# Will this change to a Trainium2 kernel pass its check?

The kernel runs 3 model parts in a row (fnetb, mingru, cerebras) on the 8 cores of one Trainium2 chip. It is written with Tile and Bass and kept as a source tree under src/, which a build step joins into one file. The check builds it, runs it in the instruction-level simulator with the race detector on, and compares the outputs with a reference. The source before the change passes.

## The change

~~~diff
--- a/src/cerebras/dense.py
+++ b/src/cerebras/dense.py
@@ -45,6 +45,7 @@
         to, bank = out[:, 384 * b : 384 * b + 384], c.bank[b]
         tick.by(eng.tensor_copy(to, bank[:, 0:384]) if b % 2 else eng.copy(to, bank[:, 0:384]))
         c.holds(tick, out, bank)
+    wait(c.POOL, *c.links.sent.now)
     wait(c.POOL, *c.act.now)
     wait(c.POOL, *c.dve.now)
     c.links.deal(c.links.shares, c.mem["came"][:], out[:])
--- a/src/cerebras/heads.py
+++ b/src/cerebras/heads.py
@@ -1,14 +1,13 @@
 from concourse import mybir
 from src.common import ring
 from src.common.ready import nudge
-from src.common.tick import wait, waits
+from src.common.tick import wait
 from src.cerebras.config import Q_BIAS
 IDENTITY = mybir.ActivationFunctionType.Identity
 def of_head(ap, i):
     return ap.rearrange("p (b h) -> p h b", h=3)[:, i]
 def query(core, ready):
     c, mem, order = core, core.mem, list(ready)
-    waits(c.PE, c.second_read)
     w = c.stream.use(*(f"cq{k}" for k in range(3)))
     for i in range(3):
         for k in order:
--- a/src/cerebras/mix.py
+++ b/src/cerebras/mix.py
@@ -1,23 +1,25 @@
 from src.common.tick import wait, waits
-def new(core, spread, valued):
+def new(core, spread):
     c, mem = core, core.mem
     wait(c.PE, c.dve, spread)
-    wait(c.PE, c.act, valued)
+    wait(c.PE, c.act, c.valued)
     for i in range(3):
         to = c.bank[1][:, 0:192].rearrange("p (b h) -> p h b", h=3)[:, i]
         ins = c.PE.matmul(to, lhsT=mem["new_v"][:, 128 * i : 128 * i + 128], rhs=mem["spread"][:, i, :], start=False, stop=i == 2, skip_group_check=True)
     return ins
-def cached(core, ready, add_new):
+def whole(core, ready, spread, receive):
     c, mem, out = core, core.mem, core.bank[1]
     order = [(i, half) for half in (0, 1) for i in (0, 1, 2)] + [(i, half) for i in range(3, 16) for half in (0, 1)]
     for i, half in order:
+        if (i, half) == (10, 0):
+            receive()
         wait(c.PE, c.dve, ready[half])
         waits(c.PE, c.stream.placed[f"value{i}"])
         for q in range(3 * i, 3 * i + 3):
             for s in (2 * half, 2 * half + 1):
                 lhsT, rhs = mem["values"][:, q, 128 * s : 128 * s + 128], mem["weights_t"][:, s, 4 * q : 4 * q + 4]
                 c.PE.matmul(out[:, 4 * q : 4 * q + 4], lhsT=lhsT, rhs=rhs, start=q == s == 0, stop=False, skip_group_check=True)
-    ins = add_new()
+    ins = new(c, spread)
     c.marks["mixed"] = c.pe, c.pe.by(ins)
     wait(c.DVE, *c.pe.now)
     v = c.dve.by(c.DVE.tensor_copy(mem["mix_t"][:], out[:, 0:192]))
--- a/src/cerebras/out.py
+++ b/src/cerebras/out.py
@@ -7,7 +7,7 @@
     wait(c.PE, c.pool, c.sliced)
     c.PE.matmul(out, lhsT=mem["ident"][:], rhs=mem["x_slice"][:], start=True, stop=False)
     c.PE.matmul(out, lhsT=mem["ones"][:], rhs=mem["o_bias"][:], start=False, stop=False)
-    warm(c, 40)
+    warm(c, 12)
     wait(c.PE, *c.links.mix.now)
     for head in range(12):
         g, i = divmod(head, 3)
--- a/src/cerebras/pair.py
+++ b/src/cerebras/pair.py
@@ -11,7 +11,6 @@
     wait(c.DVE, c.pe, k)
     piece = c.bank[3][:, 0:384].rearrange("p (i t) -> p i t", i=3)[:, :, 64:128]
     v = c.dve.by(c.DVE.tensor_copy(mem["k_out"][:].rearrange("p (i t) -> p i t", i=3), piece))
-    wait(c.POOL, *c.links.pair[4].now)
     wait(c.POOL, c.dve, v)
     c.links.to_pair(c.links.keys, c.links.sent, mem["k_in"][:], mem["k_out"][:])
     c.holds(c.dve, mem["k_out"], c.bank[3])
@@ -46,5 +45,5 @@
     ring.done(c, 4, c.act)
     c.holds(c.pe, *c.names("ident", "v_in"), c.bank[4])
     c.holds(c.act, mem["new_v"])
-    return c.act.n
+    c.valued = c.act.n
 
--- a/src/cerebras/plan.py
+++ b/src/cerebras/plan.py
@@ -4,8 +4,8 @@
     "quarter": ("const", 6624, (128, 192), BF),
     "flipped_keys": ("keys", 0, (128, 192, 128), BF), "values": ("values", 0, (128, 48, 512), BF),
     "row_in": ("act", 16896, (128, 768), BF), "rows_in": ("act", 23040, (128, 768), BF), "stat_in": ("act", 39584, (128, 8), F32),
-    "h_half": ("act", 6144, (128, 6, 128), BF), "gained": ("act", 7680, (128, 384), F32), "k_out": ("act", 9216, (128, 192), BF),
-    "k_in": ("act", 9600, (128, 192), BF), "v_out": ("act", 9984, (128, 384), BF), "v_in": ("act", 10752, (64, 384), BF),
+    "h_half": ("act", 10240, (128, 6, 128), BF), "gained": ("act", 1536, (128, 384), F32), "k_out": ("act", 11776, (128, 192), BF),
+    "k_in": ("act", 18432, (128, 192), BF), "v_out": ("act", 23040, (128, 384), BF), "v_in": ("act", 21696, (64, 384), BF),
     "all_mix": ("act", 26112, (128, 8, 192), BF),
     "all_x": ("act", 18432, (128, 8, 102), F32), "x_sent": ("act", 29600, (128, 102), F32), "h_t": ("act", 3072, (128, 12, 64), BF), "q_t": ("act", 4608, (128, 192), BF),
     "k_t": ("act", 4992, (128, 192), BF), "qk": ("act", 5376, (128, 192), F32), "new_v": ("act", 36608, (64, 384), BF),
--- a/src/common/shared.py
+++ b/src/common/shared.py
@@ -4,7 +4,7 @@
     "send": ("act", 12288, (128, 768), BF), "rows": ("act", 13824, (128, 768), BF), "keep": ("act", 15360, (128, 768), BF),
     **{f"recv{e}": ("act", 16896 + 1536 * e, (128, 768), BF) for e in range(4)},
     "stat": ("act", 39424, (128, 8), F32), "raw": ("act", 39456, (128, 12), F32), "spare": ("act", 39520, (128, 8), F32),
-    "recv4": ("act", 19968, (128, 768), BF), "own": ("act", 38528, (128, 2, 128), BF),
+    "recv4": ("act", 33120, (128, 768), BF), "own": ("act", 38528, (128, 2, 128), BF),
     "square_sums": ("act", 39552, (128, 2), F32), "diag": ("act", 13824, (128, 128), BF),
 }
 
--- a/src/plan.py
+++ b/src/plan.py
@@ -28,8 +28,8 @@
     rows.insert(rows.index(down[3]), lambda: core.stream.keep(DEEP))
     deep, shallow = (lambda: core.stream.keep(DEEP)), (lambda: core.stream.keep(DEPTH))
     rows += [*gates[1:3], shallow, *gates[3:], *keys(2, 4), *y, *o, *keys(4, 7), deep, *gated[:2], *early(0, 2), *keys(7, 10), *gated[2:], shallow]
-    rows += [*gated_down, *early(2, 4), deep, *early(4, 8), *keys(10, 14), shallow, *keys(14, 16), *later(8, 12), ("block sent",), *heads[:2], ("rows sent",)]
-    rows += [*heads[2:], *later(12, 16), *dense[:4]]
-    rows += [("mixed",), lambda: core.stream.cut_at(SHORT), *dense[4:7], ("summed",), *dense[7:9], lambda: core.stream.cut_at(RUN), *dense[9:]]
+    rows += [*keys(10, 14), *gated_down, deep, *early(2, 8), shallow, *keys(14, 16), *later(8, 12), ("block sent",), *heads[:2], ("rows sent",)]
+    rows += [*heads[2:], *later(12, 16), *dense[:7]]
+    rows += [("mixed",), lambda: core.stream.cut_at(SHORT), *dense[7:9], ("summed",), lambda: core.stream.cut_at(RUN), *dense[9:]]
     core.stream.list(rows)
 
--- a/src/schedule.py
+++ b/src/schedule.py
@@ -137,19 +137,20 @@
     summed = sums.receive(c, 3)
     rows = c.mem["rows"]
     a, d = sums.copy(c, 0, rows, [n for _, n in summed])
-    c.second = blocks.product(c, 1, counts)
+    c.gated = counts
     wait(c.POOL, *c.links.cast.now)
     wait(c.POOL, c.act, a)
     wait(c.POOL, c.dve, d)
     row_in, stat_in = c.mem["row_in"], c.mem["stat_in"][:, 0:4]
     own, other = (lambda t: lambda r: t[64 * (r % 2) : 64 * (r % 2) + 64]), (lambda t: lambda r: t[64 - 64 * (r % 2) : 128 - 64 * (r % 2)])
-    c.marks["rows sent"] = c.pool, c.links.fan_out(c.links.rows, (row_in[0:64], own(rows[:])))
+    c.links.fan_out(c.links.rows, (row_in[0:64], own(rows[:])))
+    c.marks["rows sent"] = c.pool, c.links.fan_out(c.links.others, (row_in[64:128], other(rows[:])))
     c.stream.pump()
     counted = norm.stats(c, [rows[:, 0:384], rows[:, 384:768]], cerebras.EPS, True, [(c.act, a), (c.dve, d)], quick=True)
     wait(c.POOL, *counted[1])
     stat = c.mem["stat"][:, 0:4]
-    v = c.links.fan_out(c.links.stats, (stat_in[0:64], own(stat)), await_=(c.links.rows, c.links.stats))
-    c.links.fan_out(c.links.others, (row_in[64:128], other(rows[:])), (stat_in[64:128], other(stat)))
+    c.links.fan_out(c.links.stats, (stat_in[0:64], own(stat)))
+    v = c.links.fan_out(c.links.others, (stat_in[64:128], other(stat)), await_=(c.links.rows, c.links.stats))
     c.holds(c.pool, *c.names("rows", "row_in", "stat", "stat_in"))
     c.holds(c.dve, rows)
     return v
@@ -166,8 +167,6 @@
     assert c.keys.n == BANKS
     c.stream.pump()
     normalized = intake.normalize(c, [(c.pool, arrived)], slice(0, 64))
-    a, d = sums.send(c, 4, c.second)
-    c.second_read = [(c.act, a), (c.dve, d)]
     warm(c, 24)
     ready = intake.flip(c, normalized)
     normalized = intake.normalize(c, [c.links.others.now], slice(64, 128))
@@ -177,9 +176,8 @@
     preload(c, F.Exp)
     scores.cached(c, c.keys, q, 0, 48)
     k = heads.key(c, half)
+    pair.send_key(c, k)
     residual(c)
-    pair.send_key(c, k)
-    blocks.second(c)
     scores.cached(c, c.keys, q, 48, 160)
     multiplied = scores.multiply(c, q, pair.receive_key(c))
     scored = scores.cached(c, c.keys, q, 160, 192)
@@ -189,12 +187,15 @@
     shared = lambda: pair.send_value(c, heads.value(c))
     d, a, spread = weights.rows(c, scored, new, shared)
     ready = weights.columns(c, d, a)
-    mixed = mix.cached(c, ready, lambda: mix.new(c, spread, pair.receive_value(c)))
+    mixed = mix.whole(c, ready, spread, lambda: pair.receive_value(c))
     preload(c, F.Sqrt)
     mix.exchange(c, mixed)
     c.stream.pump()
+    a, d = sums.send(c, 4, blocks.product(c, 1, c.gated))
+    c.second_read = [(c.act, a), (c.dve, d)]
 def dense_part(c):
     output.exchange(c, output.project(c))
+    blocks.second(c)
     c.stream.pump()
     c.holds(c.pool, *c.parts[0])
     wait(c.POOL, *c.dve.now)
~~~

## Review

No result has been printed yet; the change moves act tiles, reorders the streamed weights, delays blocks.product(1) and blocks.second, and drops two waits. Which files and lines of src/ touch the second product, second_read, the links and the sent mark?

~~~text
$ grep -rnE 'second|links\.(sent|pair|keys|others|rows|stats|cast|shares|mix)|def (to_pair|fan_out|deal|holds|warm)' src
src/schedule.py:140:    c.second = blocks.product(c, 1, counts)
src/schedule.py:141:    wait(c.POOL, *c.links.cast.now)
src/schedule.py:146:    c.marks["rows sent"] = c.pool, c.links.fan_out(c.links.rows, (row_in[0:64], own(rows[:])))
src/schedule.py:151:    v = c.links.fan_out(c.links.stats, (stat_in[0:64], own(stat)), await_=(c.links.rows, c.links.stats))
src/schedule.py:152:    c.links.fan_out(c.links.others, (row_in[64:128], other(rows[:])), (stat_in[64:128], other(stat)))
src/schedule.py:158:    wait(c.POOL, *c.links.others.now)
src/schedule.py:169:    a, d = sums.send(c, 4, c.second)
src/schedule.py:170:    c.second_read = [(c.act, a), (c.dve, d)]
src/schedule.py:173:    normalized = intake.normalize(c, [c.links.others.now], slice(64, 128))
src/schedule.py:182:    blocks.second(c)
src/common/sums.py:24:        wait(eng, *c.links.sent.now)
src/common/sums.py:28:    c.sum_sent = c.pool, c.links.to_pair(c.links.pair[e], c.links.sent, into[:], out[:])
src/common/sums.py:33:    wait(c.PE, *c.links.pair[e].now)
src/common/core.py:29:    def holds(self, tick, *tensors):
src/common/held.py:9:        self.second = {n: held(eng, (1 - half) * n, n) for n in (6, 12)}
src/common/exchange.py:30:    def to_pair(self, arrived, read, theirs, mine):
src/common/exchange.py:45:    def deal(self, arrived, theirs, mine):
src/common/exchange.py:69:    def fan_out(self, arrived, *pieces, await_=()):
src/common/ready.py:2:def warm(core, n):
src/plan.py:19:    later = lambda a, b: cerebras.values(ins, values, a, b, "values, second half")
src/mingru/trail.py:23:    c.free["values, second half"] = [c.dve.now]
src/mingru/blocks.py:23:def second(core):
src/mingru/blocks.py:25:    wait(c.DVE, *c.links.pair[4].now)
src/mingru/blocks.py:26:    waits(c.DVE, c.second_read)
src/mingru/carry.py:6:    return flat[:, bass.ds(places.first[width], width)], flat[:, bass.ds(places.second[width], width)]
src/mingru/carry.py:9:    first, second = in_order(c, c.mem["last"], 12)
src/mingru/carry.py:12:    v = c.dve.by(V.tensor_tensor(two(step[:]), two(first), second[:, 6:12].unsqueeze(1).broadcast_to([128, 2, 6]), op=A.mult))
src/mingru/carry.py:14:    v = c.dve.by(V.tensor_tensor(step[:, 0:6], step[:, 0:6], second[:, 0:6], op=A.add))
src/mingru/carry.py:52:    first, second = in_order(c, c.mem["carry"], 6)
src/mingru/carry.py:55:    v = c.dve.by(V.tensor_tensor(second, entering, ends[:, 6:12], op=A.mult))
src/mingru/carry.py:57:    v = c.dve.by(V.tensor_tensor(second, second, ends[:, 0:6], op=A.add))
src/cerebras/mix.py:29:    waits(c.POOL, [c.links.sent.now, c.links.lent.now])
src/cerebras/mix.py:32:    c.links.gather(c.links.mix, mem["all_mix"][:], mem["mix_t"][:], settle=False)
src/cerebras/dense.py:50:    c.links.deal(c.links.shares, c.mem["came"][:], out[:])
src/cerebras/dense.py:57:    wait(c.PE, *c.links.shares.now)
src/cerebras/heads.py:11:    waits(c.PE, c.second_read)
src/cerebras/out.py:11:    wait(c.PE, *c.links.mix.now)
src/cerebras/pair.py:14:    wait(c.POOL, *c.links.pair[4].now)
src/cerebras/pair.py:16:    c.links.to_pair(c.links.keys, c.links.sent, mem["k_in"][:], mem["k_out"][:])
src/cerebras/pair.py:21:    wait(c.PE, *c.links.keys.now)
(41 lines in all)
~~~

The grep shows the second product in use in src/schedule.py, with second_read waited on by heads.query and blocks.second. How do the remaining lines of src/schedule.py order attention and the dense part?

~~~text
$ cat -n src/schedule.py | sed -n '162,240p'
162	def attention(c, arrived):
163	    mem = c.mem
164	    c.stream.pump()
165	    c.keys.flip("adadadada")
166	    assert c.keys.n == BANKS
167	    c.stream.pump()
168	    normalized = intake.normalize(c, [(c.pool, arrived)], slice(0, 64))
169	    a, d = sums.send(c, 4, c.second)
170	    c.second_read = [(c.act, a), (c.dve, d)]
171	    warm(c, 24)
172	    ready = intake.flip(c, normalized)
173	    normalized = intake.normalize(c, [c.links.others.now], slice(64, 128))
174	    warm(c, 6)
175	    q = heads.query(c, ready)
176	    half = intake.flip_others(c, normalized)
177	    preload(c, F.Exp)
178	    scores.cached(c, c.keys, q, 0, 48)
179	    k = heads.key(c, half)
180	    residual(c)
181	    pair.send_key(c, k)
182	    blocks.second(c)
183	    scores.cached(c, c.keys, q, 48, 160)
184	    multiplied = scores.multiply(c, q, pair.receive_key(c))
185	    scored = scores.cached(c, c.keys, q, 160, 192)
186	    new = scores.new(c, multiplied)
187	    c.stream.pump()
188	    scored = scores.copy(c, scored)
189	    shared = lambda: pair.send_value(c, heads.value(c))
190	    d, a, spread = weights.rows(c, scored, new, shared)
191	    ready = weights.columns(c, d, a)
192	    mixed = mix.cached(c, ready, lambda: mix.new(c, spread, pair.receive_value(c)))
193	    preload(c, F.Sqrt)
194	    mix.exchange(c, mixed)
195	    c.stream.pump()
196	def dense_part(c):
197	    output.exchange(c, output.project(c))
198	    c.stream.pump()
199	    c.holds(c.pool, *c.parts[0])
200	    wait(c.POOL, *c.dve.now)
201	    send_rows(c, 1, lambda r: c.mem["keep" if r % 2 else "rows"][:])
202	    warm(c, 90)
203	    ready = widen.flip(c, widen.normalize(c))
204	    preload(c, F.Gelu_apprx_tanh)
205	    warm(c, 12)
206	    dense.exchange(c, dense.shares(c, ready))
207	    c.holds(c.pool, *c.parts[1])
208	    warm(c, 30)
209	    last.finish(c, dense.total(c), c.third)
~~~

The grep shows blocks.second waiting on links.pair[4] and second_read. Which banks, weights and tiles do the functions of src/mingru/blocks.py read and write?

~~~text
$ cat -n src/mingru/blocks.py | sed -n '1,50p'
1	from concourse import bass, mybir
2	from src.common import sums
3	from src.common.tick import wait, waits
4	ADD = mybir.AluOpType.add
5	def mark_own(core):
6	    c, own, ident = core, core.mem["own"], core.mem["ident"]
7	    v = c.dve.by(c.DVE.memset(own[:], 0.0))
8	    wait(c.DVE, c.dve, v)
9	    c.dve.by(c.DVE.tensor_copy(own[:].rearrange("p b t -> p (b t)")[:, bass.ds(c.slots[0][0], 128)], ident[:]))
10	    c.holds(c.dve, own, ident)
11	def product(core, b, counts):
12	    c, mem = core, core.mem
13	    w, terms = c.stream.use(*(f"md{k}" for k in range(4))), []
14	    for f in range(8):
15	        rhs = lambda h, f=f: w[f // 2][:, f % 2, 384 * h : 384 * h + 384]
16	        terms.append((mem["hidden"][:, f, 128 * b : 128 * b + 128], rhs, (c.dve, counts[f // 2, 1])))
17	    terms.append((mem["own"][:, b, :], lambda h: mem["keep"][:, 384 * h : 384 * h + 384], c.owned))
18	    done = sums.product(c, b, terms)
19	    c.holds(c.pe, *c.names("hidden", "own", "keep"))
20	    if b:
21	        c.stream.free(*(f"md{k}" for k in range(4)))
22	    return done
23	def second(core):
24	    c, mem = core, core.mem
25	    wait(c.DVE, *c.links.pair[4].now)
26	    waits(c.DVE, c.second_read)
27	    c.dve.by(c.DVE.tensor_tensor(mem["keep"][:], mem["send"][:], mem["recv4"][:], op=ADD))
28	    c.holds(c.dve, *c.names("keep", "send", "recv4"))
~~~

The grep shows sums.send waiting on links.sent and filling pair[e]. Which tiles and banks do send, receive and copy in src/common/sums.py use?

~~~text
$ cat -n src/common/sums.py | sed -n '1,70p'
1	from src.common.tick import wait
2	def product(core, s, terms):
3	    c, counts = core, []
4	    for h in (0, 1):
5	        for i, (lhsT, rhs, ready) in enumerate(terms):
6	            if ready:
7	                wait(c.PE, *ready)
8	            ins = c.PE.matmul(c.bank[2 * s + h][:, 0:384], lhsT=lhsT, rhs=rhs(h), start=i == 0, stop=i == len(terms) - 1)
9	        counts.append(c.pe.by(ins))
10	    c.holds(c.pe, c.bank[2 * s], c.bank[2 * s + 1])
11	    return counts
12	def copy(core, s, out, counts):
13	    c = core
14	    wait(c.ACT, c.pe, counts[0])
15	    a = c.act.by(c.ACT.copy(out[:, 0:384], c.bank[2 * s][:, 0:384]))
16	    wait(c.DVE, c.pe, counts[1])
17	    d = c.dve.by(c.DVE.tensor_copy(out[:, 384:768], c.bank[2 * s + 1][:, 0:384]))
18	    c.holds(c.act, out, c.bank[2 * s])
19	    c.holds(c.dve, out, c.bank[2 * s + 1])
20	    return a, d
21	def send(core, e, counts, s=1):
22	    c, out, into = core, core.mem["send"], core.mem[f"recv{e}"]
23	    for eng in (c.ACT, c.DVE):
24	        wait(eng, *c.links.sent.now)
25	    a, d = copy(c, s, out, counts)
26	    wait(c.POOL, c.act, a)
27	    wait(c.POOL, c.dve, d)
28	    c.sum_sent = c.pool, c.links.to_pair(c.links.pair[e], c.links.sent, into[:], out[:])
29	    c.holds(c.pool, into, out)
30	    return a, d
31	def receive(core, e):
32	    c, counts, came = core, [], core.mem[f"recv{e}"]
33	    wait(c.PE, *c.links.pair[e].now)
34	    for h in (0, 1):
35	        ins = c.PE.matmul(c.bank[h][:, 0:384], lhsT=c.mem["ident"][:], rhs=came[:, 384 * h : 384 * h + 384], start=False, stop=True, skip_group_check=True)
36	        counts.append((c.pe, c.pe.by(ins)))
37	    c.holds(c.pe, came, c.mem["ident"], c.bank[0], c.bank[1])
38	    return counts
39	def share(core, e, xt, ready):
40	    c = core
41	    for tick, n in ready:
42	        wait(c.POOL, tick, n)
43	    c.links.to_pair(c.links.shared[e], c.links.lent, xt[:, 1], xt[:, 0])
44	    c.holds(c.pool, xt)
45	    return [ready, [c.links.shared[e].now]]
~~~

The change gives recv4, h_half, gained, k_out, k_in, v_out and v_in new offsets in the act region. Which tiles of src/ lie in that region and at what offsets and shapes?

~~~text
$ grep -rnE '"act", [0-9]' src
src/common/shared.py:3:    "xt0": ("act", 0, (128, 2, 6, 128), BF), "xt1": ("act", 3072, (128, 2, 6, 128), BF), "hidden": ("act", 6144, (128, 12, 256), BF),
src/common/shared.py:4:    "send": ("act", 12288, (128, 768), BF), "rows": ("act", 13824, (128, 768), BF), "keep": ("act", 15360, (128, 768), BF),
src/common/shared.py:5:    **{f"recv{e}": ("act", 16896 + 1536 * e, (128, 768), BF) for e in range(4)},
src/common/shared.py:6:    "stat": ("act", 39424, (128, 8), F32), "raw": ("act", 39456, (128, 12), F32), "spare": ("act", 39520, (128, 8), F32),
src/common/shared.py:7:    "recv4": ("act", 19968, (128, 768), BF), "own": ("act", 38528, (128, 2, 128), BF),
src/common/shared.py:8:    "square_sums": ("act", 39552, (128, 2), F32), "diag": ("act", 13824, (128, 128), BF),
src/fnetb/plan.py:7:    "wide": ("values", LATER + 9216, (128, 768), F32), "gain_row": ("act", 23040, (1, 768), BF), "bias_row": ("act", 24576, (1, 768), BF),
src/mingru/plan.py:10:    "step_t": ("act", 35680, (12, 128), F32), "steps_t": ("act", 31584, (96, 2, 128), F32), "picked": ("act", 32608, (96, 128), F32), "opened": ("act", 3072, (128, 2, 256), BF),
src/cerebras/plan.py:6:    "row_in": ("act", 16896, (128, 768), BF), "rows_in": ("act", 23040, (128, 768), BF), "stat_in": ("act", 39584, (128, 8), F32),
src/cerebras/plan.py:7:    "h_half": ("act", 6144, (128, 6, 128), BF), "gained": ("act", 7680, (128, 384), F32), "k_out": ("act", 9216, (128, 192), BF),
src/cerebras/plan.py:8:    "k_in": ("act", 9600, (128, 192), BF), "v_out": ("act", 9984, (128, 384), BF), "v_in": ("act", 10752, (64, 384), BF),
src/cerebras/plan.py:9:    "all_mix": ("act", 26112, (128, 8, 192), BF),
src/cerebras/plan.py:10:    "all_x": ("act", 18432, (128, 8, 102), F32), "x_sent": ("act", 29600, (128, 102), F32), "h_t": ("act", 3072, (128, 12, 64), BF), "q_t": ("act", 4608, (128, 192), BF),
src/cerebras/plan.py:11:    "k_t": ("act", 4992, (128, 192), BF), "qk": ("act", 5376, (128, 192), F32), "new_v": ("act", 36608, (64, 384), BF),
src/cerebras/plan.py:12:    "spread": ("act", 37376, (64, 3, 64), BF), "scores": ("act", 0, (128, 192), F32), "weights": ("act", 768, (64, 384), BF),
src/cerebras/plan.py:13:    "fourfold": ("act", 23040, (64, 3, 4, 128), BF), "weights_t": ("act", 34656, (128, 4, 192), BF), "mix_t": ("act", 36192, (128, 192), BF),
src/cerebras/plan.py:14:    "x_own": ("act", 37760, (128, 192), F32), "end_bias": ("act", 30368, (1, 192), BF),
src/cerebras/plan.py:15:    "x_slice": ("act", 30752, (128, 192), BF), "peak": ("act", 31136, (64, 16), F32), "y_own": ("act", 31200, (128, 192), BF),
src/cerebras/plan.py:16:    "wide_rows": ("act", 31584, (128, 1536), BF), "h2_t": ("act", 0, (128, 12, 128), BF), "hidden3": ("act", 3072, (128, 6, 128), BF),
src/cerebras/plan.py:17:    "shares": ("act", 6144, (128, 1536), BF), "came": ("act", 9216, (128, 8, 192), BF),
~~~

The plan gives offsets in bytes, so v_out moves to 23040, where fourfold lies, and recv4 to 33120, inside wide_rows. Among the open hazards are v_out against fourfold, v_in against recv3, recv4 against wide_rows, and h_half against hidden. Which waits and banks does src/cerebras/pair.py use?

~~~text
$ cat -n src/cerebras/pair.py | sed -n '1,60p'
1	from src.common import ring
2	from src.common.tick import wait
3	from src.cerebras.config import K_BIAS
4	from src.cerebras.heads import of_head
5	from concourse import mybir
6	A = mybir.AluOpType
7	def own(bank):
8	    return bank[:, 0:384].rearrange("p (i t) -> p i t", i=3)[:, :, 0:64]
9	def send_key(core, k):
10	    c, mem = core, core.mem
11	    wait(c.DVE, c.pe, k)
12	    piece = c.bank[3][:, 0:384].rearrange("p (i t) -> p i t", i=3)[:, :, 64:128]
13	    v = c.dve.by(c.DVE.tensor_copy(mem["k_out"][:].rearrange("p (i t) -> p i t", i=3), piece))
14	    wait(c.POOL, *c.links.pair[4].now)
15	    wait(c.POOL, c.dve, v)
16	    c.links.to_pair(c.links.keys, c.links.sent, mem["k_in"][:], mem["k_out"][:])
17	    c.holds(c.dve, mem["k_out"], c.bank[3])
18	    c.holds(c.pool, *c.names("k_in", "k_out"))
19	def receive_key(core):
20	    c, mem = core, core.mem
21	    wait(c.PE, *c.links.keys.now)
22	    wait(c.PE, *c.dve.now)
23	    v = c.pe.by(c.PE.matmul(own(c.bank[3]), lhsT=mem["ident"][:], rhs=mem["k_in"][:].rearrange("p (i t) -> p i t", i=3), start=False, stop=True, skip_group_check=True))
24	    wait(c.DVE, c.pe, v)
25	    for i in range(3):
26	        ins = c.DVE.tensor_scalar(of_head(mem["k_t"][:], i), own(c.bank[3])[:, i, :], c.columns.col(K_BIAS, i), None, op0=A.add)
27	    c.holds(c.pe, *c.names("ident", "k_in"), c.bank[3])
28	    c.dve.by(ins)
29	    c.holds(c.dve, mem["k_t"], mem["cols"], c.bank[3])
30	    return c.dve.n
31	def send_value(core, v):
32	    c, mem = core, core.mem
33	    wait(c.ACT, c.pe, v)
34	    a = c.act.by(c.ACT.copy(mem["v_out"][64:128, :], c.bank[4][64:128, 0:384]))
35	    wait(c.POOL, c.act, a)
36	    c.links.to_pair(c.links.news, c.links.sent, mem["v_in"][:], mem["v_out"][64:128, :])
37	    c.holds(c.act, mem["v_out"], c.bank[4])
38	    c.holds(c.pool, *c.names("v_in", "v_out"))
39	def receive_value(core):
40	    c, mem, out = core, core.mem, core.bank[4][0:64, 0:384]
41	    wait(c.PE, *c.links.news.now)
42	    wait(c.PE, *c.act.now)
43	    v = c.pe.by(c.PE.matmul(out, lhsT=mem["ident"][0:64, 0:64], rhs=mem["v_in"][:], start=False, stop=True, skip_group_check=True))
44	    wait(c.ACT, c.pe, v)
45	    c.act.by(c.ACT.copy(mem["new_v"][:], out))
46	    ring.done(c, 4, c.act)
47	    c.holds(c.pe, *c.names("ident", "v_in"), c.bank[4])
48	    c.holds(c.act, mem["new_v"])
49	    return c.act.n
~~~

The schedule calls weights.rows and weights.columns, and fourfold after the change lies on v_out. The second product will overwrite banks 2 and 3 after the mix. What do the first 40 lines of src/cerebras/weights.py write and wait for?

~~~text
$ grep -rnE . src/cerebras/weights.py
1:from concourse import mybir
2:from src.common import softmax
3:from src.common.tick import wait
4:from src.cerebras.config import SCALE
5:A = mybir.AluOpType
6:COPY = mybir.ActivationFunctionType.Copy
7:def rows(core, scored, new, meanwhile):
8:    c, mem, peak = core, core.mem, core.mem["peak"]
9:    wait(c.PE, c.dve, scored)
10:    for i in range(3):
11:        lhsT = mem["scores"][:].rearrange("p (b h) -> p h b", h=3)[:, i]
12:        ins = c.PE.transpose(c.bank[3][0:64, 128 * i : 128 * i + 128], lhsT, mem["ident32"][:])
13:    v = c.pe.by(ins)
14:    ready = [(c.pe, v), (c.pe, new)]
15:    r = softmax.exponentials(c, c.bank[3][0:64, 0:384], c.bank[2][0:64, 0:3], mem["weights"], peak, ready, SCALE)
16:    meanwhile()
17:    wait(c.DVE, c.dve, r)
18:    wait(c.ACT, c.dve, r)
19:    out, source = mem["fourfold"], mem["weights"][:].rearrange("p (i s n) -> p i s n", i=3, s=4)
20:    for i in range(3):
21:        to = out[:, i].rearrange("p s (f n) -> p s f n", f=4)
22:        inp = source[:, i].unsqueeze(2).broadcast_to([64, 4, 4, 32])
23:        if i == 2:
24:            a = c.act.by(c.ACT.activation(to, inp, COPY, scale=peak[:, 6 + i : 7 + i]))
25:        else:
26:            d = c.dve.by(c.DVE.tensor_scalar(to, inp, peak[:, 6 + i : 7 + i], None, op0=A.mult))
27:    w = c.dve.by(c.DVE.tensor_tensor(peak[:, 12:15], peak[:, 9:12], peak[:, 6:9], op=A.mult))
28:    wait(c.DVE, c.dve, w)
29:    for i in range(3):
30:        s = c.dve.by(c.DVE.tensor_scalar(mem["spread"][:, i, :], mem["ident"][0:64, 0:64], peak[:, 12 + i : 13 + i], None, op0=A.mult))
31:    c.holds(c.pe, *c.names("scores", "ident32"), c.bank[3])
32:    c.holds(c.act, mem["weights"], peak, out, c.bank[3])
33:    c.holds(c.dve, mem["weights"], peak, out, *c.names("spread", "ident"), c.bank[2], c.bank[3])
34:    return d, a, s
35:def columns(core, d, a):
36:    c, mem, counts = core, core.mem, []
37:    wait(c.PE, c.dve, d)
38:    wait(c.PE, c.act, a)
39:    mask = mem["quarter"][:].unsqueeze(1).broadcast_to([128, 2, 192])
40:    for half, bank in enumerate((c.bank[0], c.bank[3])):
(50 lines in all)
~~~

v_out uses partitions 64 to 127 while fourfold has partitions 0 to 63; rows_in also lies at 23040, and gained and h_half moved. Which engines and waits do the first 40 lines of src/cerebras/intake.py use?

~~~text
$ grep -rnE . src/cerebras/intake.py
1:from concourse import bass, mybir
2:from src.common.flip import gained
3:from src.common.tick import wait, waits
4:from src.cerebras.config import BIAS, GAIN
5:A, IDENTITY = mybir.AluOpType, mybir.ActivationFunctionType.Identity
6:def normalize(core, arrived, at):
7:    c, (x, rows, st) = core, (t[at] for t in core.names("row_in", "rows_in", "stat_in"))
8:    for eng in (c.DVE, c.ACT):
9:        waits(eng, arrived)
10:    a = c.act.by(c.ACT.activation(rows[:, 512:768], x[:, 512:768], IDENTITY, bias=st[:, 3:4], scale=st[:, 2:3]))
11:    d = c.dve.by(c.DVE.tensor_scalar(rows[:, 0:512], x[:, 0:512], st[:, 0:1], st[:, 2:3], op0=A.subtract, op1=A.mult))
12:    for tick in (c.dve, c.act):
13:        c.holds(tick, *c.names("row_in", "rows_in", "stat_in"))
14:    return d, a
15:def flip(core, counts):
16:    c, mem, ready = core, core.mem, {}
17:    wait(c.PE, c.dve, counts[0])
18:    wait(c.PE, c.act, counts[1])
19:    flipped = []
20:    for h in (0, 1):
21:        for i in range(3):
22:            at = 128 * (3 * h + i)
23:            ins = c.PE.matmul(c.bank[h][:, 64 * i : 64 * i + 64], lhsT=mem["rows_in"][0:64, at : at + 128], rhs=mem["ident"][0:64, 0:64], start=True, stop=True)
24:        flipped.append(c.pe.by(ins))
25:    for h, eng, tick in ((0, c.DVE, c.dve), (1, c.ACT, c.act)):
26:        wait(eng, c.pe, flipped[h])
27:        for i in range(3):
28:            for j in (3 * h + i, 6 + 3 * h + i):
29:                ins = gained(c, h, mem["h_t"][:, j, :], c.bank[h][:, 64 * i : 64 * i + 64], c.columns.col(GAIN, j), c.columns.col(BIAS, j))
30:                ready[j] = (tick, tick.by(ins))
31:        c.holds(tick, mem["h_t"], c.bank[h], mem["cols"])
32:    c.holds(c.pe, *c.names("rows_in", "ident"), c.bank[0], c.bank[1])
33:    return {j: ready[j] for i in range(3) for j in (i, 6 + i, 3 + i, 9 + i)}
34:def flip_others(core, counts):
35:    c, mem, out, bank = core, core.mem, core.mem["h_half"], core.bank[0][:, 0:384].rearrange("p (i t) -> p i t", i=6)
36:    wait(c.PE, c.dve, counts[0])
37:    wait(c.PE, c.act, counts[1])
38:    for i in range(6):
39:        ins = c.PE.matmul(bank[:, i, :], lhsT=mem["rows_in"][64:128, 128 * i : 128 * i + 128], rhs=mem["ident"][64:128, 64:128], start=True, stop=True)
40:    v = c.pe.by(ins)
(51 lines in all)
~~~

The keep tile written by blocks.second is later sent by send_rows, and out.project now comes before it. Which tiles, banks and waits does src/cerebras/out.py use?

~~~text
$ grep -rnE . src/cerebras/out.py
1:from src.common.arena import BF
2:from src.common.ready import warm
3:from src.common.tick import wait
4:def project(core):
5:    c, mem, out = core, core.mem, core.bank[0][:, 0:192]
6:    w = c.stream.use("co")
7:    wait(c.PE, c.pool, c.sliced)
8:    c.PE.matmul(out, lhsT=mem["ident"][:], rhs=mem["x_slice"][:], start=True, stop=False)
9:    c.PE.matmul(out, lhsT=mem["ones"][:], rhs=mem["o_bias"][:], start=False, stop=False)
10:    warm(c, 40)
11:    wait(c.PE, *c.links.mix.now)
12:    for head in range(12):
13:        g, i = divmod(head, 3)
14:        lhsT = mem["all_mix"][:, 2 * g : 2 * g + 2, :].rearrange("p r (b h) -> p h (r b)", h=3)[:, i]
15:        ins = c.PE.matmul(out, lhsT=lhsT, rhs=w[:, head, :], start=False, stop=head == 11)
16:    v = c.pe.by(ins)
17:    c.stream.free("co")
18:    c.holds(c.pe, *c.names("ident", "x_slice", "ones", "o_bias", "all_mix"), c.bank[0])
19:    return v
20:def exchange(core, summed):
21:    c, mem, x = core, core.mem, core.mem["x_sent"]
22:    out = c.bank[0][:, 0:192]
23:    wait(c.DVE, c.pe, summed)
24:    c.DVE.tensor_copy(x[:, 0:96].bitcast(BF), out)
25:    v = c.dve.by(c.DVE.bn_stats(x[:, 96:102], out))
26:    c.marks["summed"] = c.dve, v
27:    c.dve.by(c.DVE.tensor_copy(mem["x_own"][:], out))
28:    wait(c.POOL, c.dve, v)
29:    c.links.gather(c.links.x, mem["all_x"][:], x[:])
30:    c.holds(c.dve, x, mem["x_own"], c.bank[0])
31:    c.holds(c.pool, x, mem["all_x"])
~~~

The wide_rows tile covers 31584 to 34656, and recv4 after the change lies at 33120 to 34656 inside it. Which lines of src/cerebras/widen.py write wide_rows, and which wait before that write?

~~~text
$ grep -rnE . src/cerebras/widen.py
1:from src.common import norm
2:from src.common.arena import BF
3:from src.common.flip import gained
4:from src.common.tick import wait
5:from src.cerebras.config import EPS, MLP_BIAS, MLP_GAIN
6:def normalize(core):
7:    c, mem, x, rows = core, core.mem, core.mem["all_x"], core.mem["wide_rows"]
8:    for eng in (c.DVE, c.ACT):
9:        wait(eng, *c.links.x.now)
10:    ready = norm.aggregate(c, x[:, :, 96:102], EPS, True, quick=True)
11:    wait(c.ACT, *ready[1])
12:    wait(c.DVE, *ready[0])
13:    ready = []
14:    for j, (scale, tick) in enumerate([(norm.on_dve, c.dve)] * 3 + [(norm.on_act, c.act)]):
15:        to = rows[:, 384 * j : 384 * j + 384].rearrange("p (r d) -> p r d", r=2)
16:        ready.append((tick, scale(c, to, x[:, 2 * j : 2 * j + 2, 0:96].bitcast(BF), True)))
17:    for tick in (c.dve, c.act):
18:        c.holds(tick, x, rows, mem["stat"])
19:    return ready
20:def flip(core, ready):
21:    c, mem, flipped, came = core, core.mem, {}, {}
22:    for j in (0, 3, 1, 2):
23:        wait(c.PE, *ready[j])
24:        for i in range(3):
25:            at = 384 * j + 128 * i
26:            ins = c.PE.matmul(c.bank[j][:, 128 * i : 128 * i + 128], lhsT=mem["wide_rows"][:, at : at + 128], rhs=mem["ident"][:], start=True, stop=True)
27:        flipped[j] = c.pe.by(ins)
28:    for j in (0, 3, 1, 2):
29:        eng, tick = (c.ACT, c.act) if j >= 2 else (c.DVE, c.dve)
30:        wait(eng, c.pe, flipped[j])
31:        for i in range(3):
32:            k = 3 * j + i
33:            ins = gained(c, j >= 2, mem["h2_t"][:, k, :], c.bank[j][:, 128 * i : 128 * i + 128], c.columns.col(MLP_GAIN, k), c.columns.col(MLP_BIAS, k))
34:            came[k] = (tick, tick.by(ins))
35:        c.holds(tick, mem["h2_t"], mem["cols"], c.bank[j])
36:    c.holds(c.pe, *c.names("wide_rows", "ident"), *c.bank[0:4])
37:    return {k: came[k] for pair in zip((9, 10, 11, 6, 7, 8), range(6)) for k in pair}
~~~

The widen lines make ACT write bytes 33888 to 34656 of wide_rows, inside moved recv4, after ready[1] of norm.aggregate. On which engine does norm.aggregate in src/common/norm.py start to compute that ready[1]?

~~~text
$ grep -rnE . src/common/norm.py
1:from concourse import mybir
2:from src.common.consts import EPS
3:from src.common.rsqrt import rsqrt
4:from src.common.tick import wait
5:A = mybir.AluOpType
6:IDENTITY, SQRT = mybir.ActivationFunctionType.Identity, mybir.ActivationFunctionType.Sqrt
7:def halves(core):
8:    return [core.bank[h][:, 0:384] for h in (0, 1)]
9:def stats(core, pieces, eps, centred, ready=(), keep=None, of="", quick=False):
10:    c, raw = core, core.mem["raw" + of]
11:    for i in (0, 1):
12:        if ready:
13:            wait(c.DVE, *ready[i])
14:        if keep is not None:
15:            if i:
16:                wait(c.DVE, c.act, a)
17:            wait(c.ACT, *((c.dve, v) if i else ready[1]))
18:            a = c.act.by(c.ACT.copy(keep[:, 384 * (1 - i) : 384 * (1 - i) + 384], pieces[1 - i]))
19:        v = c.dve.by(c.DVE.bn_stats(raw[:, 6 * i : 6 * i + 6], pieces[i]))
20:    if keep is not None:
21:        c.holds(c.act, keep)
22:        c.kept = a
23:    wait(c.DVE, c.dve, v)
24:    c.holds(c.dve, raw)
25:    return aggregate(c, raw[:], eps, centred, of, quick)
26:def aggregate(core, raw, eps, centred, of="", quick=False):
27:    c, st = core, core.mem["stat" + of]
28:    v = c.dve.by(c.DVE.bn_aggr(st[:, 0:2], raw))
29:    wait(c.DVE, c.dve, v)
30:    if not centred:
31:        v = c.dve.by(c.DVE.scalar_tensor_tensor(st[:, 1:2], st[:, 0:1], st[:, 0:1], st[:, 1:2], op0=A.mult, op1=A.add))
32:        wait(c.DVE, c.dve, v)
33:    if quick:
34:        return quick_root(c, v, eps, centred, of)
35:    v = rsqrt(c, st[:, 1:2], eps, st)
36:    if centred:
37:        wait(c.DVE, c.dve, v)
38:        v = c.dve.by(c.DVE.tensor_scalar(st[:, 3:4], st[:, 0:1], st[:, 2:3], -1.0, op0=A.mult, op1=A.mult))
39:    c.holds(c.dve, st)
40:    return (c.dve, v), (c.dve, v)
(76 lines in all)
~~~

With norm.aggregate starting on DVE, does quick_root make the ACT count behind ready[1] wait for that DVE count?

~~~text
$ cat -n src/common/norm.py | sed -n '41,76p'
41	def quick_root(core, v, eps, centred, of=""):
42	    c, st, i = core, core.mem["stat" + of], EPS.index(eps)
43	    wait(c.ACT, c.dve, v)
44	    a = c.act.by(c.ACT.activation(st[:, 4:5], st[:, 1:2], SQRT, bias=c.mem["eps"][:, i : i + 1], scale=1.0))
45	    wait(c.DVE, c.act, a)
46	    v = n = c.dve.by(c.DVE.reciprocal(st[:, 2:3], st[:, 4:5]))
47	    if centred:
48	        wait(c.DVE, c.dve, v)
49	        n = c.dve.by(c.DVE.tensor_scalar(st[:, 3:4], st[:, 0:1], st[:, 2:3], -1.0, op0=A.mult, op1=A.mult))
50	    c.holds(c.dve, st)
51	    c.holds(c.act, st, c.mem["eps"])
52	    return (c.dve, v), (c.dve, n)
53	def on_dve(core, out, piece, centred, of=""):
54	    c, st = core, core.mem["stat" + of]
55	    if centred:
56	        return c.dve.by(c.DVE.tensor_scalar(out, piece, st[:, 0:1], st[:, 2:3], op0=A.subtract, op1=A.mult))
57	    return c.dve.by(c.DVE.tensor_scalar(out, piece, st[:, 2:3], None, op0=A.mult))
58	def on_act(core, out, piece, centred, of=""):
59	    c, st = core, core.mem["stat" + of]
60	    return c.act.by(c.ACT.activation(out, piece, IDENTITY, bias=st[:, 3:4] if centred else 0.0, scale=st[:, 2:3]))
61	def diagonal(core, ready):
62	    c, st, diag = core, core.mem["stat"], core.mem["diag"]
63	    wait(c.DVE, *ready[0])
64	    v = c.dve.by(c.DVE.tensor_scalar(diag[:], c.mem["ident"][:], st[:, 2:3], None, op0=A.mult))
65	    c.holds(c.dve, st, diag, c.mem["ident"])
66	    return v
67	def scale(core, pieces, centred, ready, of=""):
68	    c, st, rows, n = core, core.mem["stat" + of], core.mem["rows" + of], pieces[0].shape[1]
69	    wait(c.ACT, *ready[1])
70	    wait(c.DVE, *ready[0])
71	    wait(c.DVE, c.act, c.kept)
72	    a = on_act(c, rows[:, n:768], pieces[1], centred, of)
73	    d = on_dve(c, rows[:, 0:n], pieces[0], centred, of)
74	    c.holds(c.dve, st, rows)
75	    c.holds(c.act, st, rows)
76	    return d, a
~~~

Lines 41 to 49 of src/common/norm.py answer yes: ACT waits for the DVE count, and DVE issues it after blocks.second, so ACT writes wide_rows after recv4 was read. Key freeing and exchange.py stayed unread. Does the check agree that the moved tiles are ordered?

## Verdict

1. The second product, its send and blocks.second move behind mix.exchange and output.exchange; seven tiles move; two waits go.
2. hidden: product(1) reads the upper 256 bytes of each 512-byte chunk f 0 to 7, all within bytes 6400 to 10239. h_half (10240), gained (1536) and k_out (11776) lie outside. Remote writes to came (9216 to 12287) follow widen's x wait, and each x gather follows product(1) on PE.
3. v_in lies on recv3. PE consumed that in sums.receive(c, 3), before POOL sends this core's key; the partner's value follows receive_key on PE.
4. v_out and fourfold share bytes, but send_value uses partitions 64 to 127 and fourfold 0 to 63; PE read rows_in before v_out is written.
5. recv4 (33120 to 34655) lies in wide_rows. blocks.second reads it on DVE; bn_aggr follows on DVE, quick_root makes ACT wait for it, and DVE waits for later counts.
6. Banks 2 and 3: PE waits in weights.columns for the DVE and ACT counts of weights.rows, and in the mix for the DVE counts that weights.columns returns.
7. sent is awaited by sums.send, mix.exchange and, with the change, dense.exchange.
8. Open: key freeing and exchange.py. The heaviest risk, recv4, is ordered.

Forecast: passes.

## The check

~~~text
tile_stack_fnetb_mingru_cerebras.py: 53 modules, 1889 lines
Relative error of output 0 in the simulator: 3.646e-03
Relative error of output 1 in the simulator: 6.559e-03
Relative error of output 2 in the simulator: 7.595e-03
1 passed
~~~

## What the pass rests on

The check answered that the changed kernel passes, with relative errors of 3.646e-03, 6.559e-03 and 7.595e-03; it does not show why. The delayed product(1) reads hidden after intake.flip_others has written h_half. Does returning h_half to byte 6144 alone make the kernel fail, and with which message?

The new offset of h_half in src/cerebras/plan.py keeps h_half off chunks 0 to 7 of hidden until the delayed blocks.product(c, 1, c.gated), though it still lies inside hidden. That product reads the upper half of each of chunks 0 to 7 of hidden; the chunks start at byte 6144 and are 512 bytes each. With h_half back at 6144 its 1536 bytes cover chunks 0 to 2, and flip_others fills them long before the product. Each access stays ordered through PE and DVE, so the matmul of product should read bytes that were last written through h_half: a bad read, not a data race.

~~~diff
--- a/src/cerebras/plan.py
+++ b/src/cerebras/plan.py
@@ -4,7 +4,7 @@
     "quarter": ("const", 6624, (128, 192), BF),
     "flipped_keys": ("keys", 0, (128, 192, 128), BF), "values": ("values", 0, (128, 48, 512), BF),
     "row_in": ("act", 16896, (128, 768), BF), "rows_in": ("act", 23040, (128, 768), BF), "stat_in": ("act", 39584, (128, 8), F32),
-    "h_half": ("act", 10240, (128, 6, 128), BF), "gained": ("act", 1536, (128, 384), F32), "k_out": ("act", 11776, (128, 192), BF),
+    "h_half": ("act", 6144, (128, 6, 128), BF), "gained": ("act", 1536, (128, 384), F32), "k_out": ("act", 11776, (128, 192), BF),
     "k_in": ("act", 18432, (128, 192), BF), "v_out": ("act", 23040, (128, 384), BF), "v_in": ("act", 21696, (64, 384), BF),
     "all_mix": ("act", 26112, (128, 8, 192), BF),
     "all_x": ("act", 18432, (128, 8, 102), F32), "x_sent": ("act", 29600, (128, 102), F32), "h_t": ("act", 3072, (128, 12, 64), BF), "q_t": ("act", 4608, (128, 192), BF),
~~~

Bad read: the simulator likely stops at a matmul in sums.product, line 8 of src/common/sums.py, because its read of hidden is potentially conflicting with h_half; no RaceCondition should be named.

~~~text
tile_stack_fnetb_mingru_cerebras.py: 53 modules, 1889 lines
E   concourse.bass_interp.WorkerFailure: Worker process crashed during simulation: 1 (exit code 1), 3 (exit code 1), 7 (exit code 1)
E   Worker 1 raised RuntimeError: Attempt to read data for sbuf tensor timed_kernel/hidden_104 (id: 17) accessed memory that's potentially conflicting with
E     - timed_kernel/h_half_157 (debug: Some(OpDebugInfo(OpDebugInfoData { op_name: None, tensorizer_id: None, filename: Some("tile_stack_fnetb_mingru_cerebras.py"), lineno: Some(79), bass_funcname: Some("common_arena__Arena.place"), kernel_name: Some("test_tile_stack_fnetb_mingru_cerebras:timed_kernel"), 
E    [len(self.mem_ids) = 175]
E   caused by RuntimeError: in instruction I-8242: OpDebugInfo(OpDebugInfoData { op_name: None, tensorizer_id: None, filename: Some("tile_stack_fnetb_mingru_cerebras.py"), lineno: Some(1165), bass_funcname: Some("common_sums__product"), kernel_name: Some("test_tile_stack_fnetb_mingru_cerebras:timed_kernel"), 
E   (The other workers' errors are in this exception's `raised`, and on stderr.)
1 failed
~~~

## Why

In the changed kernel, blocks.product(c, 1, c.gated) follows mix.exchange in src/schedule.py, so it reads hidden after flip_others has filled h_half. The kernel passed with h_half at byte 10240 in src/cerebras/plan.py: still inside hidden, but past chunks 0 to 7, from which this product reads. With h_half alone put back at 6144, over chunks 0 to 2, worker 1 raised in sums.product on a read of hidden potentially conflicting with h_half. The runs do not isolate the other moved tiles, such as recv4 inside wide_rows, the dropped waits or the reordered weights. Here h_half over chunks that blocks.product(1) reads failed with that product after flip_others, h_half past them held, and the source before the change held with the overlap and the product earlier.

Read before the verdict: src/schedule.py:162-240, src/mingru/blocks.py:1-50, src/common/sums.py:1-70, src/cerebras/pair.py:1-60, src/common/norm.py:41-76.
